# Will this change to a Trainium2 kernel pass its check?

The kernel runs 3 model parts in a row (opt350, modernb, gemma1b) on the 8 cores of one Trainium2 chip. It is written with Tile and Bass and kept as a source tree under src/, which a build step joins into one file. The check builds it, runs it in the instruction-level simulator with the race detector on, and compares the outputs with a reference. The source before the change passes.

## The change

~~~diff
--- a/src/common/stream.py
+++ b/src/common/stream.py
@@ -3,41 +3,55 @@
 from src.common.lanes import At, columns
 RUN = 1152
 RING = 12
+AHEAD = 4
 RATE = 0.26e6
 ISSUE = 0.4
 START = 2.0
 def split(cols, most=RUN):
     return next(r for r in range(min(most, cols), 0, -1) if cols % r == 0)
-def matrix(out, src, rows=P):
+def matrix(out, src, rows=P, chunks=None):
     cols = src.shape[1]
     r = split(cols)
     view = src.rearrange("(k p) c -> p k c", p=rows)
-    return [(out[:, :, at : at + r], view[:, :, at : at + r]) for at in range(0, cols, r)]
+    n = view.shape[1]
+    step = chunks or n
+    return [(out[:, k : k + step, at : at + r], view[:, k : k + step, at : at + r]) for at in range(0, cols, r) for k in range(0, n, step)]
 class Stream:
     def __init__(self, ctx, behind):
         self.ctx, self.n, self.done, self.arrival, self.queue, self.behind = ctx, 0, START, {}, {}, behind
         self.ring = [ctx.tc.alloc_semaphore(f"stream{i}") for i in range(RING)]
-    def load(self, name, transfers, engine=None, after=None):
-        ctx, sem = self.ctx, self.ring[self.n % RING]
-        self.n += 1
-        engine = engine or ctx.nc.sync
-        size = sum(columns(out) for out, _ in transfers) * transfers[0][0].shape[0] * 2
-        self.done = self.arrival[name] = max(self.done, ctx.nc.busy["tensor"] + 2.0) + max(size / RATE, ISSUE * len(transfers))
-        with ctx.tc.tile_critical(name=f"load_{name}", done={(sem, 16 * len(transfers)): [ctx.arena(name)[:]]}):
+    def load(self, name, transfers, engine=None):
+        self.section({name: transfers}, engine or self.ctx.nc.sync)
+    def section(self, loads, engine, after=None, ahead=None):
+        ctx, done, units = self.ctx, {}, []
+        for name, transfers in loads.items():
+            sem = self.ring[self.n % RING]
+            self.n += 1
+            size = sum(columns(out) * out.shape[0] for out, _ in transfers) * 2
+            self.done = self.arrival[name] = max(self.done, ctx.nc.busy["tensor"] + 2.0) + max(size / RATE, ISSUE * len(transfers))
+            done[(sem, 16 * len(transfers))] = [ctx.arena(name)[:]]
+            units += [(sem, 16 * (i + 1), *transfer) for i, transfer in enumerate(transfers)]
+        with ctx.tc.tile_critical(name="load_" + "_".join(loads), done=done):
             if after is not None:
                 section = ctx.tc.active_crit_inst
                 info = mybir.DependencyInfo(mybir.DependencyClass.Sync, mybir.DependencyReason.DATA)
                 ctx.tc.add_manual_dep(section, after.ins.name, info, reason="pace of the weight stream")
-            for out, in_ in transfers:
+            for n, (sem, _, out, in_) in enumerate(units):
+                if ahead and n >= ahead:
+                    engine.wait_ge(*units[n - ahead][:2])
                 engine.dma_start(out=out, in_=in_).then_inc(sem, 16)
     def later(self, name, make):
         self.queue[name] = make
     def sent(self, exchange):
-        arena = self.ctx.arena
-        for name in self.behind.get(exchange, "").split():
-            here, arena.now = arena.now, arena.phase_of[arena.bufs[name].born]
-            self.load(name, self.queue.pop(name)(), after=self.ctx.nc.last_of[arena.lane])
-            arena.now = here
+        arena, names = self.ctx.arena, self.behind.get(exchange, "").split()
+        if not names:
+            return
+        here, loads = arena.now, {}
+        for name in names:
+            arena.now = arena.phase_of[arena.bufs[name].born]
+            loads[name] = self.queue.pop(name)()
+        self.section(loads, self.ctx.nc.sync, self.ctx.nc.last_of[arena.lane], AHEAD)
+        arena.now = here
     def need(self, *names):
         assert not any(name in self.queue for name in names), f"{names} are needed before schedule.LOADS starts them"
         return At(max(self.arrival[name] for name in names))
--- a/src/gemma1b/load.py
+++ b/src/gemma1b/load.py
@@ -5,8 +5,11 @@
 from src.common.vectors import Columns
 from src.gemma1b.config import CH, FC, HEADS, KVC, QC, SEQ, SPLIT, WIDE
 GAINS = ("g_a", "g_a2", "g_m", "g_m2")
+RUN = 6
 def keys(ctx, name):
-    return [(ctx.arena(f"g_{name}")[:, b], ctx.ins[f"gemma1b_{name}_past"][b, 0].rearrange("(p c) e -> p c e", c=CH)) for b in range(SEQ)]
+    view = lambda b: ctx.ins[f"gemma1b_{name}_past"][b, 0].rearrange("(p c) e -> p c e", c=CH)
+    runs = [slice(c, min(c + RUN, CH)) for c in range(0, CH, RUN)]
+    return [(ctx.arena(f"g_{name}")[:, b, c], view(b)[:, c]) for b in range(SEQ) for c in runs]
 def qkv(ctx):
     w, at, parts = ctx.arena("g_wqkv"), 0, []
     for name, width in (("q", QC), ("k", KVC), ("v", KVC)):
@@ -14,7 +17,7 @@
         at += width
     return parts
 def queue(ctx):
-    whole = lambda name, source, rows=P: (name, lambda: matrix(ctx.arena(name)[:], ctx.ins[f"gemma1b_{source}"][:, :], rows))
+    whole = lambda name, source, rows=P: (name, lambda: matrix(ctx.arena(name)[:], ctx.ins[f"gemma1b_{source}"][:, :], rows, 1))
     for name, make in [
         ("g_wqkv", lambda: qkv(ctx)), ("g_k", lambda: keys(ctx, "k")),
         ("g_v", lambda: keys(ctx, "v")), whole("g_wgate", "w_gate"), whole("g_wo", "w_o"), whole("g_wdown", "w_down", FC), whole("g_wup", "w_up"),
--- a/src/modernb/load.py
+++ b/src/modernb/load.py
@@ -2,5 +2,5 @@
 WEIGHTS = {"m_wq": "w_q", "m_wk": "w_k", "m_wv": "w_v", "m_wo": "w_o", "m_wgate": "w_gate", "m_wup": "w_up", "m_wdown": "w_down"}
 def queue(ctx):
     for name, source in WEIGHTS.items():
-        ctx.stream.later(name, lambda name=name, source=source: matrix(ctx.arena(name)[:], ctx.ins[f"modernb_{source}"][:, :]))
+        ctx.stream.later(name, lambda name=name, source=source: matrix(ctx.arena(name)[:], ctx.ins[f"modernb_{source}"][:, :], chunks=1))
 
~~~

## Review

The diff merges the loads behind one exchange into one critical section with several semaphores and adds waits on the issuing engine. This read asks how src/common/stream.py looks in full before the change and where in it load is called with an after argument.

~~~text
$ cat -n src/common/stream.py | sed -n '1,60p'
1	from concourse import mybir
2	from src.common.base import P
3	from src.common.lanes import At, columns
4	RUN = 1152
5	RING = 12
6	RATE = 0.26e6
7	ISSUE = 0.4
8	START = 2.0
9	def split(cols, most=RUN):
10	    return next(r for r in range(min(most, cols), 0, -1) if cols % r == 0)
11	def matrix(out, src, rows=P):
12	    cols = src.shape[1]
13	    r = split(cols)
14	    view = src.rearrange("(k p) c -> p k c", p=rows)
15	    return [(out[:, :, at : at + r], view[:, :, at : at + r]) for at in range(0, cols, r)]
16	class Stream:
17	    def __init__(self, ctx, behind):
18	        self.ctx, self.n, self.done, self.arrival, self.queue, self.behind = ctx, 0, START, {}, {}, behind
19	        self.ring = [ctx.tc.alloc_semaphore(f"stream{i}") for i in range(RING)]
20	    def load(self, name, transfers, engine=None, after=None):
21	        ctx, sem = self.ctx, self.ring[self.n % RING]
22	        self.n += 1
23	        engine = engine or ctx.nc.sync
24	        size = sum(columns(out) for out, _ in transfers) * transfers[0][0].shape[0] * 2
25	        self.done = self.arrival[name] = max(self.done, ctx.nc.busy["tensor"] + 2.0) + max(size / RATE, ISSUE * len(transfers))
26	        with ctx.tc.tile_critical(name=f"load_{name}", done={(sem, 16 * len(transfers)): [ctx.arena(name)[:]]}):
27	            if after is not None:
28	                section = ctx.tc.active_crit_inst
29	                info = mybir.DependencyInfo(mybir.DependencyClass.Sync, mybir.DependencyReason.DATA)
30	                ctx.tc.add_manual_dep(section, after.ins.name, info, reason="pace of the weight stream")
31	            for out, in_ in transfers:
32	                engine.dma_start(out=out, in_=in_).then_inc(sem, 16)
33	    def later(self, name, make):
34	        self.queue[name] = make
35	    def sent(self, exchange):
36	        arena = self.ctx.arena
37	        for name in self.behind.get(exchange, "").split():
38	            here, arena.now = arena.now, arena.phase_of[arena.bufs[name].born]
39	            self.load(name, self.queue.pop(name)(), after=self.ctx.nc.last_of[arena.lane])
40	            arena.now = here
41	    def need(self, *names):
42	        assert not any(name in self.queue for name in names), f"{names} are needed before schedule.LOADS starts them"
43	        return At(max(self.arrival[name] for name in names))
~~~

The printed lines show that stream.py draws semaphores from a ring of 12 and sets arena.now per tensor. Line 42 names schedule.LOADS. This read of src/schedule.py asks which names stand behind each exchange.

~~~text
$ cat -n src/schedule.py | sed -n '1,80p'
1	from contextlib import ExitStack
2	from types import SimpleNamespace
3	from src.common.arena import Arena
4	from src.common.consts import Consts
5	from src.common.exchange import Exchange
6	from src.common.gelu import COMMON_SET, load_table
7	from src.common.lanes import FLIGHTS, FREE, Lanes, Meter, ordered
8	from src.common.pipeline import Pipeline, Steps
9	from src.common.stream import Stream
10	from src.gemma1b import attention as g_attention
11	from src.gemma1b import ffn as g_ffn
12	from src.gemma1b import finish as g_finish
13	from src.gemma1b import load as g_load
14	from src.gemma1b import plan as g_plan
15	from src.gemma1b import qkv as g_qkv
16	from src.modernb import attention as m_attention
17	from src.modernb import ffn as m_ffn
18	from src.modernb import finish as m_finish
19	from src.modernb import keys as m_keys
20	from src.modernb import load as m_load
21	from src.modernb import plan as m_plan
22	from src.modernb import qkv as m_qkv
23	from src.modernb import tables as m_tables
24	from src.modernb.config import FAST, SET0, SET1
25	from src.opt350 import attention, ffn, finish, load, proj, qkv
26	from src.opt350 import plan as opt_plan
27	from src.opt350.config import BLOCKS
28	B0, B1 = BLOCKS
29	PHASES = [
30	    ("o_load", "", "", ""),
31	    ("", "", "o_qkv0 o_attn0", ""),
32	    ("m_load_a", "o_proj0 o_gather0 o_ffn0", "o_xT1 gains0 windows o_qkv1 ropes o_attn1", ""),
33	    ("m_load_f", "o_sum0 m_norm0 m_qkv0 m_keys0", "o_attn1b o_mix1 gains1 o_proj1 o_gather1", "gainsm0 g_tables gainsm1"),
34	    ("g_load_k", "m_attnf m_projf m_ffnf g_in", "o_ffn1 switch o_sum1", ""),
35	    ("g_load_w", "g_qkv g_rope", "room", "g_keys behind_g_keys"),
36	    ("g_load_o", "g_scores g_mix", "m_norm1 m_qkv1", ""),
37	    ("g_load_d", "g_swap g_proj", "m_keys1 m_q1 o_y0", ""),
38	    ("", "g_up g_down g_out", "m_attn0 m_attn1 m_proj1 m_hid1 m_ffn", "m_proj0 m_hid0"),
39	    ("", "", "m_out", ""),
40	]
41	PHASE_OF = {name: i for i, row in enumerate(PHASES) for names in row for name in names.split()}
42	NEEDS = {
43	    "o_gather0": "gains0", "m_norm0": "windows ropes", "g_scores": "g_keys", "switch": "m_keys0",
44	    "g_qkv": "g_tables switch", "g_keys": "m_keys0", "m_keys1": "switch",
45	    "g_swap": "switch", "g_up": "m_qkv1", "m_attn0": "m_keys0", "m_proj0": "m_attn0",
46	    "o_sum1": "gainsm1", "m_hid0": "m_attn1", "m_hid1": "m_hid0", "m_ffn": "h_of_g_up",
47	}
48	FASTER = {"g_up": "m_attn1", "o_sum0": "o_proj1 gainsm0"}
49	REQUIRES = {name: f"{NEEDS.get(name, '')} {FASTER.get(name, '')}" for name in {**NEEDS, **FASTER}}
50	TURNS = {"o_ffn0": ("o_attn1b", "o_mix1"), "m_proj0": ("m_attn1",)}
51	LOADS = {
52	    "o_x100": "m_wq m_wk m_wv", "o_mix1": "m_wo", "o_part0": "m_wgate", "o_x111": "m_wup", "m_keys0": "m_wdown g_wqkv",
53	    "o_part1": "g_k g_v", "m_keys1": "g_wo", "g_keys": "g_wgate", "g_mix": "g_wup g_wdown",
54	}
55	def stages(ctx):
56	    attend1, attend1b, attend1c = attention.in_parts(ctx, B1)
57	    m_attend0, m_attend1 = m_attention.in_parts(ctx)
58	    return {
59	        "o_qkv0": lambda: [ctx.consts.products(), qkv.transpose_x(ctx, B0), ctx.consts.more_products(), qkv.qkv(ctx, B0, ctx.columns.turn)],
60	        "o_attn0": lambda: [attention.attend(ctx, B0.tiles), proj.exchange_mix(ctx, B0)],
61	        "gains0": lambda: [load.early_gains(ctx, B0)],
62	        "gains1": lambda: [load.early_gains(ctx, B1)],
63	        "o_xT1": lambda: [qkv.transpose_x(ctx, B1)],
64	        "windows": lambda: [m_tables.windows(ctx)],
65	        "ropes": lambda: [m_tables.ropes(ctx)],
66	        "g_tables": lambda: [g_load.constants(ctx)],
67	        "o_qkv1": lambda: [qkv.qkv(ctx, B1)],
68	        "o_proj0": lambda: [proj.project(ctx, B0)],
69	        "o_gather0": lambda: [proj.gather_x1(ctx, B0)],
70	        "o_ffn0": lambda: [ffn.up(ctx, B0), ffn.down(ctx, B0)],
71	        "o_attn1": lambda: [attend1()],
72	        "o_attn1b": lambda: [attend1b()],
73	        "o_sum0": lambda: [finish.finish(ctx, B0)],
74	        "o_mix1": lambda: [attend1c(), proj.exchange_mix(ctx, B1)],
75	        "m_norm0": lambda: [m_keys.send_fast_rows(ctx), m_qkv.norm(ctx, SET0)],
76	        "m_qkv0": lambda: [m_qkv.qkv(ctx, SET0)],
77	        "m_keys0": lambda: [m_keys.exchange(ctx, SET0)],
78	        "o_proj1": lambda: [proj.project(ctx, B1)],
79	        "o_gather1": lambda: [proj.gather_x1(ctx, B1)],
80	        "m_attnf": lambda: [m_attention.attend_fast(ctx)],
~~~

The printed files name an arena object with now, phase_of, bufs and born. This search asks where the arena and last_of are defined and which other code uses wait_ge or tile_critical.

~~~text
$ grep -rnE 'class |phase_of|last_of|wait_ge|tile_critical|\.born' src
src/opt350/config.py:8:class Block:
src/modernb/config.py:12:class Set:
src/common/clock.py:16:class Clock:
src/common/arena.py:9:class Buf:
src/common/arena.py:34:def place(bufs, phase_of, limit=SBUF_BYTES, tries=800):
src/common/arena.py:36:    life = {b.name: (phase_of[b.born], phase_of[b.dies]) for b in bufs}
src/common/arena.py:43:        span = min(life[q.name][0] for q in below), max(phase_of[b.dies] for b in above)
src/common/arena.py:50:    used = [sum(b.bytes for b in bufs if life[b.name][0] <= i <= life[b.name][1]) for i in range(max(phase_of.values()) + 1)]
src/common/arena.py:68:class Arena:
src/common/arena.py:69:    def __init__(self, tc, bufs, phase_of):
src/common/arena.py:72:        self.offsets, self.top = place(bufs, phase_of)
src/common/arena.py:73:        self.phase_of, self.now, self.lane = phase_of, 0, "main"
src/common/arena.py:78:        self.before = {b.name: [q.name for q in bufs if self.shares(b, q) and phase_of[q.dies] <= phase_of[b.born] and q.dies != b.born] for b in bufs}
src/common/arena.py:85:        return all(self.can_make(b.name) for b in self.bufs.values() if b.born == stage and b.name not in self.tiles)
src/common/arena.py:87:        return {b.name: [q for q in self.before[b.name] if self.bufs[q].dies not in self.traced] for b in self.bufs.values() if b.born == stage and not self.can_make(b.name)}
src/common/arena.py:95:        lo, hi = self.phase_of[b.born], self.phase_of[b.dies]
src/common/arena.py:96:        assert lo <= self.now <= hi, f"{name} lives in phases {lo}..{hi} ({b.born}..{b.dies}), used in {self.now}"
src/common/stream.py:16:class Stream:
src/common/stream.py:26:        with ctx.tc.tile_critical(name=f"load_{name}", done={(sem, 16 * len(transfers)): [ctx.arena(name)[:]]}):
src/common/stream.py:38:            here, arena.now = arena.now, arena.phase_of[arena.bufs[name].born]
src/common/stream.py:39:            self.load(name, self.queue.pop(name)(), after=self.ctx.nc.last_of[arena.lane])
src/common/lanes.py:7:class At:
src/common/lanes.py:31:class Engine:
src/common/lanes.py:32:    SKIP = ("dma_start", "preload_act_table_set", "partition_id", "wait_ge")
src/common/lanes.py:53:                meter.last_of[meter.arena.lane] = made
src/common/lanes.py:56:class Meter:
src/common/lanes.py:61:        self.ready, self.last, self.last_of, self.section = 0.0, None, {}, None
src/common/lanes.py:81:class Lanes:
src/common/lanes.py:95:        arena.now, arena.lane = arena.phase_of[name], lane
src/common/consts.py:5:class Consts:
src/common/vectors.py:2:class Columns:
src/common/tiled.py:4:class Rows:
src/common/exchange.py:5:class Exchange:
src/common/pipeline.py:5:class Pipeline:
src/common/pipeline.py:21:            with self.ctx.tc.tile_critical(name=f"{self.name}{self.n}", done=done):
src/common/pipeline.py:26:                    engine.wait_ge(full, 1)
src/common/pipeline.py:30:class Steps:
src/build.py:43:class Module:
src/build.py:112:            self.edit(n.lineno, line.index(n.name.encode(), line.index(b"class " if isinstance(n, ast.ClassDef) else b"def ", n.col_offset) + 4), n.name, self.prefix + n.name)
~~~

The printed LOADS groups several names behind one exchange, and line 96 of src/common/arena.py asserts a tensor's phase life. In the new section, arena(name) runs after the loop left arena.now at the last name. This read asks what that assertion and tile making do.

~~~text
$ cat -n src/common/arena.py | sed -n '60,125p'
60	            order, best, top = new, placed, height
61	    assert top <= limit, f"the plan needs {top} bytes of a partition, {limit} are there; live in each phase: {used}"
62	    offsets = {b.name: o for b, o in best}
63	    for over, below in glued.items():
64	        for q, next_one in zip(below, below[1:]):
65	            offsets[next_one.name] = offsets[q.name] + q.bytes
66	        offsets |= {b.name: offsets[below[0].name] + b.at for b in every if b.over == over}
67	    return offsets, top
68	class Arena:
69	    def __init__(self, tc, bufs, phase_of):
70	        self.tc = tc
71	        self.bufs = {b.name: b for b in bufs}
72	        self.offsets, self.top = place(bufs, phase_of)
73	        self.phase_of, self.now, self.lane = phase_of, 0, "main"
74	        self.tiles, self.consts, self.turns, self.traced = {}, {}, {}, set()
75	        self.bank_order, self.unread, self.held, self.bank_count = list(range(MAIN_BANKS)), set(), set(), {}
76	        self.fast_turn = 4
77	        self.fast_rests, self.quiet = True, [0.0] * 8
78	        self.before = {b.name: [q.name for q in bufs if self.shares(b, q) and phase_of[q.dies] <= phase_of[b.born] and q.dies != b.born] for b in bufs}
79	    def shares(self, b, q):
80	        at, to = self.offsets[b.name], self.offsets[q.name]
81	        return b is not q and at < to + q.bytes and to < at + b.bytes
82	    def can_make(self, name):
83	        return all(self.bufs[q].dies in self.traced for q in self.before[name])
84	    def can_start(self, stage):
85	        return all(self.can_make(b.name) for b in self.bufs.values() if b.born == stage and b.name not in self.tiles)
86	    def blockers(self, stage):
87	        return {b.name: [q for q in self.before[b.name] if self.bufs[q].dies not in self.traced] for b in self.bufs.values() if b.born == stage and not self.can_make(b.name)}
88	    def open(self, stack):
89	        tc = self.tc
90	        self.pool = stack.enter_context(tc.tile_pool(name="plan", bufs=1))
91	        self.small = stack.enter_context(tc.tile_pool(name="work", bufs=2))
92	        self.banks = stack.enter_context(tc.tile_pool(name="banks", bufs=1, space=bass.MemoryType.PSUM))
93	    def __call__(self, name):
94	        b = self.bufs[name]
95	        lo, hi = self.phase_of[b.born], self.phase_of[b.dies]
96	        assert lo <= self.now <= hi, f"{name} lives in phases {lo}..{hi} ({b.born}..{b.dies}), used in {self.now}"
97	        if name not in self.tiles:
98	            busy = [q for q in self.before[name] if self.bufs[q].dies not in self.traced]
99	            assert not busy, f"{name} lies on bytes of {busy}, which are still in use"
100	            self.tiles[name] = self.pool.tile(list(b.shape), b.dtype, name=name, offset=self.offsets[name])
101	        return self.tiles[name]
102	    def slot(self, name):
103	        n = self.turns[name] = self.turns.get(name, -1) + 1
104	        t = self(name)
105	        return t[:, n % t.shape[1]]
106	    def work(self, name, shape, dtype, bufs=2):
107	        name = f"{name}_{self.lane}"
108	        return self.small.tile(list(shape), dtype, name=name, tag=name, bufs=bufs)
109	    def const(self, value):
110	        if value not in self.consts:
111	            t = self.consts[value] = self.small.tile([128, 1], F32, name=f"const{len(self.consts)}", bufs=1)
112	            self.tc.nc.gpsimd.memset(t[:], value)
113	        return self.consts[value]
114	    def bank(self, shape, dtype=F32, tag="any"):
115	        tag = {
116	            ("fast", "any"): "fast", ("fast", "mix"): "fast", ("fast", "x2"): "turn",
117	            ("main", "any"): "main", ("main", "x2"): "mix", ("side", "any"): "main", ("side", "x2"): "main",
118	        }.get((self.lane, tag), tag)
119	        if tag not in ("main", "borrowed"):
120	            at = {"fast": self.fast_turn, "turn": 6, "mix": 7}[tag]
121	            if tag == "fast":
122	                at = 9 - at if at in self.held else at
123	                assert at not in self.held, "both banks of the fast lane are held"
124	                self.fast_turn, self.bank_count[at] = 9 - at, 1
125	            return self.bank_at(at, shape, dtype)
~~~

The groups name weights of gemma1b and modernb, whose lives decide the arena assertion and the sharing of memory. This search asks for the birth and death stages of the gemma1b buffers in src/gemma1b/plan.py.

~~~text
$ grep -rnE 'Buf\(|[gm]_w|g_k"|g_v"' src/gemma1b/plan.py
10:    Buf("g_k", (128, SEQ, CH, HD), BF16, "g_load_k", "g_keys"),
11:    Buf("g_kT", (128, SEQ, 2, S), BF16, "g_keys", "g_scores"),
12:    Buf("g_v", (128, SEQ, CH, HD), BF16, "g_load_k", "g_mix"),
13:    Buf("g_wqkv", (128, KC, QKV), BF16, "m_load_f", "g_qkv"),
14:    Buf("g_wgate", (128, KC, FH), BF16, "g_load_o", "g_up", over="g_k"),
15:    Buf("g_wo", (128, 8, D), BF16, "g_load_o", "g_proj", over="m_wk m_wv"),
16:    Buf("g_wup", (128, KC, FH), BF16, "g_load_d", "g_up", over="g_kT"),
17:    Buf("g_wdown", (FC, 8, D), BF16, "g_load_d", "g_down"),
18:    Buf("g_vectors", (6, 128), BF16, "o_load", "g_tables"),
19:    Buf("g_gain_rows", (4, D), BF16, "o_load", "g_tables"),
20:    Buf("g_p", (128, 1152), BF16, "g_scores", "g_mix"),
21:    Buf("g_x", (128, WIDE), BF16, "g_in", "g_proj"),
22:    Buf("g_x4", (128, WIDE), F32, "g_proj", "g_out"),
23:    Buf("g_h", (128, WIDE), BF16, "g_in", "g_up"),
24:    Buf("g_hT", (128, KC, 32), BF16, "g_in", "g_up"),
25:    Buf("g_junk", (128, WIDE), BF16, "g_in", "g_out"),
26:    Buf("g_cols", (TOK, QKV), F32, "g_in", "g_rope"),
27:    Buf("g_rows", (TOK, QKV), F32, "switch", "g_scores", over="o_x1R10 o_x1R11", at=6144),
28:    Buf("g_vwide", (TOK, SEQ, 8, HD // 8), BF16, "g_in", "g_mix"),
29:    Buf("g_vn", (1, SEQ, HD), BF16, "g_in", "g_mix"),
30:    Buf("g_pT", (128, 9, 128), BF16, "g_mix", "g_mix"),
31:    Buf("g_m", (64, HD), BF16, "g_mix", "g_swap"),
32:    Buf("g_mixR", (64, HD), BF16, "switch", "g_proj", over="o_x1R10 o_x1R11", at=6912),
33:    Buf("g_mixS", (128, 8, 32), BF16, "g_swap", "g_proj"),
34:    Buf("g_gelu", (128, FT), F32, "g_up", "g_up"),
35:    Buf("g_hid", (128, FT), BF16, "g_up", "g_up"),
36:    Buf("g_hidT", (FC, 2, 128), BF16, "g_up", "g_down"),
37:    Buf("g_part", (128, WIDE), BF16, "g_down", "g_out"),
38:    Buf("g_y", (128, WIDE), BF16, "g_out", "g_out"),
39:    Buf("g_parts", (128, 8, WIDE), BF16, "switch", "g_out", over="o_qT o_kT o_v"),
~~~

The section now waits for DMA counts while other transfers on the same semaphore may still be in flight. This search asks what docs/ says on the order of DMA completions and on the race detector's rules for semaphores.

~~~text
$ grep -rnE 'semaphore race|in flight|increments can|out of order|partial|race detector' docs
(library or docs, not printed)
~~~

Arena line 96 asserts by phase; in g_k g_v (g_load_k) and g_wup g_wdown (g_load_d) both members share a birth stage. The hazards are a count reached by mixed increments, a group held by one late buffer, and a blocked sync queue. The docs search pointed to line 152 of 05-dma-engines.md; what does it say?

~~~text
$ cat -n docs/trainium-docs/engines/05-dma-engines.md | sed -n '140,165p'
(library or docs, not printed)
~~~

The docs search pointed to lines 171 and 172 of 02-tile.md, rules for critical sections. This read asks what a section with a done map does to its semaphores, when it counts as complete, and how inner waits are treated.

~~~text
$ cat -n docs/trainium-docs/programming-models/02-tile.md | sed -n '120,199p'
(library or docs, not printed)
~~~

The groups m_wq m_wk m_wv and m_wdown g_wqkv also load four modernb buffers, which nothing printed so far describes; g_wqkv was printed with the gemma1b plan. This search asks for their birth, death and overlay.

~~~text
$ grep -rnE 'Buf\(' src/modernb
src/modernb/plan.py:6:    *(Buf(f"m_w{n}", (128, KC, D), BF16, "m_load_a", "m_q1" if n == "q" else "m_qkv1") for n in "qkv"),
src/modernb/plan.py:7:    Buf("m_wo", (128, KC, D), BF16, "m_load_f", "m_proj1"),
src/modernb/plan.py:8:    Buf("m_wgate", (128, KC, F), BF16, "m_load_a", "m_ffn"),
src/modernb/plan.py:9:    Buf("m_wup", (128, KC, F), BF16, "m_load_f", "m_ffn"),
src/modernb/plan.py:10:    Buf("m_wdown", (128, HK, D), BF16, "m_load_f", "m_ffn"),
src/modernb/plan.py:11:    Buf("m_send0", (64, 2, HH, 3, 16), BF16, "m_qkv0", "m_keys0"),
src/modernb/plan.py:12:    Buf("m_send1", (64, 2, HH, 3, 32), BF16, "room", "m_keys1"),
src/modernb/plan.py:13:    Buf("m_all0", (64, 8, 2 * HH * 3 * 16), BF16, "o_qkv0", "m_attn1"),
src/modernb/plan.py:14:    Buf("m_all1", (64, 8, HH * 3 * 32), BF16, "switch", "m_attn1", over="o_x1R10 o_x1R11"),
src/modernb/plan.py:15:    Buf("m_v0", (16, D), BF16, "m_qkv0", "m_keys0"),
src/modernb/plan.py:16:    Buf("m_v1", (32, D), BF16, "room", "m_keys1"),
src/modernb/plan.py:17:    Buf("m_vall0", (128, D), BF16, "o_qkv0", "m_attn1"),
src/modernb/plan.py:18:    Buf("m_vall1", (128, 2, D), BF16, "switch", "m_attn1", over="o_hT1"),
src/modernb/plan.py:19:    Buf("m_ysend", (8, D), BF16, "m_norm0", "m_keys0"),
src/modernb/plan.py:20:    Buf("m_yall", (64, D), BF16, "o_qkv0", "m_projf"),
src/modernb/plan.py:21:    Buf("m_p", (96, 3, T), BF16, "room", "m_attn1"),
src/modernb/plan.py:22:    Buf("m_pt", (128, 3, 3, 96), BF16, "room", "m_attn1"),
src/modernb/plan.py:23:    Buf("m_raw0", (32, 2, 32), BF16, "o_load", "o_qkv1"),
src/modernb/plan.py:24:    Buf("m_raw1", (32, 2, 32), BF16, "o_load", "o_qkv1"),
src/modernb/plan.py:25:    Buf("m_gap0", (32, 192), F32, "o_load", "o_qkv1"),
src/modernb/plan.py:26:    Buf("m_gap1", (32, T), F32, "o_load", "o_qkv1"),
src/modernb/plan.py:27:    Buf("m_gapf", (32, 4, FAST_KEYS), F32, "o_load", "o_qkv1"),
src/modernb/plan.py:28:    Buf("m_qf", (64, HH * 3, 32), BF16, "m_attnf", "m_attnf"),
src/modernb/plan.py:29:    Buf("m_pf", (96, HH, FAST_KEYS), BF16, "m_attnf", "m_attnf"),
src/modernb/plan.py:30:    Buf("m_ef", (96, HH, FAST_KEYS), BF16, "m_attnf", "m_attnf"),
src/modernb/plan.py:31:    Buf("m_ptf", (FAST_KEYS, HH, 96), BF16, "m_attnf", "m_attnf"),
src/modernb/plan.py:38:            Buf(f"m_hat{n}", (128, 512), BF16, norm, f"m_norm{n}"),
src/modernb/plan.py:39:            Buf(f"m_hT{n}", (128, KC, 32), BF16, norm, end),
src/modernb/plan.py:40:            Buf(f"m_turn{n}", (96, 2, HH, 2, 32), F32, qkv, end),
src/modernb/plan.py:41:            Buf(f"m_cross{n}", (96, 2, HH, 2, 32), F32, qkv, end),
src/modernb/plan.py:42:            Buf(f"m_qk{n}", (96, 2, 256), BF16, qkv, end),
src/modernb/plan.py:43:            Buf(f"m_qT{n}", (64, HH, 96), BF16, qkv, "m_attn1"),
src/modernb/plan.py:48:        Buf(f"m_mixT{n}", (128, KC, 32), BF16, "m_attnf" if fast else "room", f"m_proj{n}"),
src/modernb/plan.py:49:        Buf(f"m_hat2{n}", (96, 256), BF16, f"m_proj{n}" if fast else "room", f"m_proj{n}"),
src/modernb/plan.py:50:        Buf(f"m_h2T{n}", (128, KC, 32), BF16, f"m_proj{n}" if fast else "room", ffn),
src/modernb/plan.py:51:        Buf(f"m_gelu{n}", (96, HT), F32, ffn, ffn),
src/modernb/plan.py:52:        Buf(f"m_hid{n}", (96, HT), BF16, ffn, ffn),
src/modernb/plan.py:53:        Buf(f"m_hidT{n}", (128, HT // 128, 96), BF16, ffn, ffn),
src/modernb/plan.py:54:        Buf(f"m_y{n}", (96, 256), BF16, ffn, "g_in" if fast else "m_out"),
~~~

Line 147 of 02-tile.md has listed values count from the section's entry, and line 157 has Tile add the entry count to the body's own waits, so offsets are right if each final count is too. Line 152 of 05-dma-engines.md says transfers in flight on one semaphore can mix. The decisive point is whether a wait at 16 times n, with later transfers of the same semaphore in flight, counts as an error. This search asks where the DMA page mentions the detector together with semaphores, waits or queues.

~~~text
$ grep -rnE '([Rr]ace|detector).*(semaphore|wait|queue)|(semaphore|queue).*(detector|[Rr]ace)' docs/trainium-docs/engines/05-dma-engines.md
(library or docs, not printed)
~~~

The docs search pointed to lines 508 to 529 of 05-dma-engines.md, a table of rules. This read asks whether one of them treats transfers sharing a semaphore and a wait between them.

~~~text
$ cat -n docs/trainium-docs/engines/05-dma-engines.md | sed -n '498,524p'
(library or docs, not printed)
~~~

The DMA table says a queue does not order two transfers; no line showed the detector's verdict on a partial count, which stays open. This search asks for the chunk counts KC, HK, CH and the widths, to see whether one tensor has several transfers in flight.

~~~text
$ grep -rnE '^[A-Z0-9, ]*(KC|HK|CH|FC|SEQ|FH|HD|QKV|D|F)\b[A-Z0-9, ]* = ' src
src/opt350/config.py:2:T, D, F = 768, 1024, 4096
src/opt350/config.py:3:HD, HEADS = 64, 2
src/opt350/config.py:6:KC = D // 128
src/gemma1b/config.py:1:TOK, D, F = 16, 1152, 6912
src/gemma1b/config.py:2:HD, HEADS = 256, 4
src/gemma1b/config.py:4:CH = S // 128
src/gemma1b/config.py:6:KC = D // 128
src/gemma1b/config.py:7:SEQ = 2
src/gemma1b/config.py:12:QKV = QC + 2 * KVC
src/gemma1b/config.py:13:FH = F // 8
src/gemma1b/config.py:15:FC = FT // 2
src/gemma1b/attention.py:6:HALF = 9
src/modernb/config.py:2:T, D, F = 384, 768, 1152
src/modernb/config.py:3:HD, HEADS = 64, 12
src/modernb/config.py:6:REACH = 64
src/modernb/config.py:7:KC = D // 128
src/modernb/config.py:10:HK = F // 128
src/common/clock.py:6:FULL, HALF = 0.43e-3, 0.84e-3
src/common/clock.py:7:DENSE, CAPPED = 6000, 0.5e-3
src/common/base.py:12:MASKED = -(2.0**100)
src/common/lanes.py:17:LEAD = 1.5
src/common/gelu.py:3:LOAD = 1.3
src/build.py:155:LOADED = {}
~~~

The config lines gave modernb KC = 768 // 128 = 6, so m_wq has six transfers on one semaphore. Before the fifth, sync waits for 16 while four transfers of that semaphore may be in flight. No page printed the detector's verdict on such a wait, so that stays open. What does the check report?

## Verdict

1. The change joins the loads behind one exchange into one section, splits matrices into chunks, and makes the issuing engine wait for unit n-4 before unit n. Before, stream.py issued no wait of its own and listed each load's full count in done=.
2. Arena lives: section calls arena(name) at the last name's phase. m_wq, m_wk and m_wv are born in m_load_a; m_wdown and g_wqkv in m_load_f; g_k and g_v in g_load_k; g_wup and g_wdown in g_load_d. The assertion at arena.py line 96 holds.
3. Blocked queue: each wait names a unit issued four units earlier on the same engine, so it has its increment ahead of it. One after covers a group. A cycle is unlikely; Tile's own waits for old readers of the bytes were not all read.
4. Counts: Tile counts listed values from entry and adjusts waits of the body, so reuse of the ring of 12 keeps each final value.
5. Mixed increments weigh most. m_wq has 768 / 128 = 6 units on one semaphore. Unit 4 waits for 16 while units 0 to 3 may be in flight. The DMA page says that a transfer runs on up to 16 engines that finish independently, that a later transfer's increments can fill the count meant for an earlier one on the same semaphore, and that one queue does not order transfers. Units 1 to 3 can therefore meet the wait meant for unit 0. No data hangs on it, but the detector likely reports the wait itself. Its exact rule was not found and stays open.

Forecast: semaphore race.

## The check

~~~text
tile_stack_opt350_modernb_gemma1b.py: 40 modules, 2123 lines
E   concourse.bass_interp.WorkerRaceCondition: Worker process crashed during simulation: 1 (exit code 1), 2 (exit code 1), 3 (exit code 1), 4 (exit code 1), 5 (exit code 1), 6 (exit code 1), 7 (exit code 1), 8 (exit code 1)
E   Worker 1 raised bass_rust.SemaphoreRace: SP (I-789) waits for semaphore $111 stream10 >= 32, which can be met by SP (I-784) (incremented it to 32) and also by SP (I-787) (incremented it to 80): on hardware the wait may pass after either.
E   (The other workers' errors are in this exception's `raised`, and on stderr.)
1 failed
~~~

## Finding the cause

The check reported SemaphoreRace: SP's wait for stream10 >= 32 can be met by I-784, which made it 32, and by I-787, which made it 80. That settles the open rule. The patch gives each of the four transfers in flight a semaphore of its own. Does the kernel pass with it?

SP waits for stream10 >= 32, and the detector names both I-784 (to 32) and I-787 (to 80) as increments that can meet it. The changed section in stream.py puts all transfers of one tensor on one ring semaphore, and the new line engine.wait_ge(*units[n - ahead][:2]) waits for a count below the total already issued when unit n and unit n-4 are of one tensor. With AHEAD = 4, four transfers are in flight; 32, 48, 64 and 80 are their four steps of 16, so the count was 16 at entry. The engines of a transfer finish independently, and a later transfer can supply the increments that the first still lacks. The old code listed the full count alone. The chunks of matrix and the inner wait set it off.

~~~diff
--- a/src/common/stream.py
+++ b/src/common/stream.py
@@ -23,14 +23,16 @@
     def load(self, name, transfers, engine=None):
         self.section({name: transfers}, engine or self.ctx.nc.sync)
     def section(self, loads, engine, after=None, ahead=None):
-        ctx, done, units = self.ctx, {}, []
+        ctx, done, units, slots = self.ctx, {}, [], ahead or 1
+        sems = [self.ring[(self.n + i) % RING] for i in range(slots)]
+        self.n += slots
         for name, transfers in loads.items():
-            sem = self.ring[self.n % RING]
-            self.n += 1
             size = sum(columns(out) * out.shape[0] for out, _ in transfers) * 2
             self.done = self.arrival[name] = max(self.done, ctx.nc.busy["tensor"] + 2.0) + max(size / RATE, ISSUE * len(transfers))
-            done[(sem, 16 * len(transfers))] = [ctx.arena(name)[:]]
-            units += [(sem, 16 * (i + 1), *transfer) for i, transfer in enumerate(transfers)]
+            first = len(units)
+            units += [(sems[n % slots], 16 * (n // slots + 1), *transfer) for n, transfer in enumerate(transfers, first)]
+            for sem, count, _, _ in units[first:][-slots:]:
+                done[(sem, count)] = [ctx.arena(name)[:]]
         with ctx.tc.tile_critical(name="load_" + "_".join(loads), done=done):
             if after is not None:
                 section = ctx.tc.active_crit_inst
~~~

The kernel likely passes. Unit n and unit n-4 share a slot, and SP waits for the full count issued on that slot before it adds to it, so one increment can meet each wait. Each tensor is listed at its last count on every slot it uses. Ring reuse by later sections may cost time.

~~~text
tile_stack_opt350_modernb_gemma1b.py: 40 modules, 2125 lines
Relative error of output 0 in the simulator: 4.240e-03
Relative error of output 1 in the simulator: 6.497e-03
Relative error of output 2 in the simulator: 9.333e-03
1 passed
~~~

The fix was run again with one part left out at a time (lines of the changed kernel):
- src/common/stream.py:26: needed; without it: E   NameError: name 'sems' is not defined
- src/common/stream.py:28: not needed, the check passes without it.
- src/common/stream.py:32: needed; without it: E   concourse.bass_interp.WorkerRaceCondition: Worker process crashed during simulation: 1 (exit code 1), 2 (exit code 1), 3 (exit code 1), 4 (exit code 1), 5 (exit code 1), 6 (exit code 1), 7 (exit c

What is left of the fix, which passes:

~~~diff
--- a/src/common/stream.py
+++ b/src/common/stream.py
@@ -23,14 +23,18 @@
     def load(self, name, transfers, engine=None):
         self.section({name: transfers}, engine or self.ctx.nc.sync)
     def section(self, loads, engine, after=None, ahead=None):
-        ctx, done, units = self.ctx, {}, []
+        ctx, done, units, slots = self.ctx, {}, [], ahead or 1
+        sems = [self.ring[(self.n + i) % RING] for i in range(slots)]
+        self.n += slots
         for name, transfers in loads.items():
             sem = self.ring[self.n % RING]
             self.n += 1
             size = sum(columns(out) * out.shape[0] for out, _ in transfers) * 2
             self.done = self.arrival[name] = max(self.done, ctx.nc.busy["tensor"] + 2.0) + max(size / RATE, ISSUE * len(transfers))
-            done[(sem, 16 * len(transfers))] = [ctx.arena(name)[:]]
-            units += [(sem, 16 * (i + 1), *transfer) for i, transfer in enumerate(transfers)]
+            first = len(units)
+            units += [(sems[n % slots], 16 * (n // slots + 1), *transfer) for n, transfer in enumerate(transfers, first)]
+            for sem, count, _, _ in units[first:][-slots:]:
+                done[(sem, count)] = [ctx.arena(name)[:]]
         with ctx.tc.tile_critical(name="load_" + "_".join(loads), done=done):
             if after is not None:
                 section = ctx.tc.active_crit_inst
~~~

## Why

In the changed src/common/stream.py, section puts all transfers of one tensor on one ring semaphore and, with AHEAD = 4, makes SP wait for unit n-4 while later units of that semaphore may be in flight. The run raised SemaphoreRace: the wait for stream10 >= 32 can be met by I-784 (to 32) and by I-787 (to 80). With the units spread over four semaphores and the pace of four kept, the check passed; with the part at line 32 left out, a WorkerRaceCondition came back, its kind cut off in the print. Here an inner wait of SP for part of the count that its section had issued on a semaphore failed; it held when it asked for all that the section had issued there so far, and the stream.py before the change had no inner wait.

Read before the verdict: src/common/stream.py:1-60, src/schedule.py:1-80, src/common/arena.py:60-125, docs/trainium-docs/engines/05-dma-engines.md:140-165, docs/trainium-docs/programming-models/02-tile.md:120-199, docs/trainium-docs/engines/05-dma-engines.md:498-524.
